# Will this change to a Trainium2 kernel pass its check?

The kernel runs 3 model parts in a row (cnx2, whispe, mpt1b) on the 8 cores of one Trainium2 chip. It is written with Tile and Bass and kept as a source tree under src/, which a build step joins into one file. The check builds it, runs it in the instruction-level simulator with the race detector on, and compares the outputs with a reference. The source before the change passes.

## The change

~~~diff
--- a/src/cnx2/grn.py
+++ b/src/cnx2/grn.py
@@ -14,7 +14,7 @@
     ps = k.bank(0, [P, 16], F32, "grn")
     k.pe.matmul(ps[0:1, 0:1], total, k.t("ones_f")[:, 0:1], start=True, stop=True)
     k.dve.tensor_copy(own, ps[0:1, 0:1])
-    x.direct("grn", every, every[:].unsqueeze(2), g, own, repeat="R p f -> S p R f")
+    x.gather(every[:].unsqueeze(2), own)
     k.dve.tensor_tensor(share, size, grn, MUL)
     fill()
     k.pe.matmul(ps[:, 8:16], k.t("ones_f")[0:1, :], every[:], start=True, stop=True)
--- a/src/common/arena.py
+++ b/src/common/arena.py
@@ -46,11 +46,12 @@
         return top
 class Arena:
     def __init__(self, plan, sbuf, psum):
-        self.plan, self.sbuf, self.psum, self.made = plan, sbuf, psum, {}
+        self.plan, self.sbuf, self.psum, self.made, self.by_tensor = plan, sbuf, psum, {}, {}
     def get(self, name):
         if name not in self.made:
             s = self.plan.specs[name]
-            self.made[name] = self.sbuf.tile(s.shape, s.dtype, name=name, offset=s.offset)
+            t = self.made[name] = self.sbuf.tile(s.shape, s.dtype, name=name, offset=s.offset)
+            self.by_tensor[t[:].tensor.name] = t
         return self.made[name]
     def bank(self, first, shape, dtype=mybir.dt.float32, name="ps"):
         return self.psum.tile(list(shape), dtype, name=f"{name}_b{first}", offset=first * BANK)
--- a/src/common/exchange.py
+++ b/src/common/exchange.py
@@ -1,7 +1,7 @@
 from src.common import deliver
 from src.common.state import BF, F32, P
 GROUPS = [list(range(8))]
-RING = 16
+RING, READS = 16, 4
 def plan(p):
     for c in range(2):
         p.add(f"rx_a{c}", [P, 3072], BF, "start", "end")
@@ -18,28 +18,29 @@
 BUFFERS = ("rx_a0", "rx_a1", "rx_b0", "rx_b1", "rx_c0", "rx_c1", "rx_grn", "rx_y0", "rx_mix", "rx_crit", "rx_n3", "rx_y1", "rx_mix3", "rx_y2")
 class Exchange:
     def __init__(self, k):
-        self.k, self.used = k, 0
-        self.block = k.tc.collective(replica_groups=GROUPS, shared_outs=[k.t(b)[:] for b in BUFFERS + deliver.BUFFERS], sems=RING)
+        self.k, self.used, self.handed = k, 0, 0
+        self.block = k.tc.collective(replica_groups=GROUPS, shared_outs=[k.t(b)[:] for b in BUFFERS + deliver.BUFFERS], sems=4)
+        self.landed = [k.tc.alloc_semaphore(f"landed_{i}") for i in range(RING)]
+        self.read = [k.tc.alloc_semaphore(f"read_{i}") for i in range(READS)]
     def __enter__(self):
         self.cc = self.block.__enter__()
         return self
     def __exit__(self, *e):
         return self.block.__exit__(*e)
     def slot(self):
+        self.handed += 1
+        return self.cc.sems[self.handed - 1]
+    def _send(self, out, in_, **pattern):
+        pool = self.k.pool
+        if self.used == 0:
+            self.cc.wait_entry_barrier(synchronizes=[out])
+        landed, read = self.landed[self.used % RING], self.read[self.used % READS]
         self.used += 1
-        return self.cc.sems[self.used % RING]
-    def _send(self, out, in_, **pattern):
-        sem = self.slot()
-        inc = self.cc.remote_dma_broadcast_einops(out, in_, remote_sem=sem, **pattern)
-        self.cc.wait_inc(sem, inc, acquire=[out])
-    def direct(self, name, out_tile, out, in_tile, in_, **pattern):
-        tc, pool = self.k.tc, self.k.pool
-        landed, read = tc.alloc_semaphore(f"{name}_landed"), tc.alloc_semaphore(f"{name}_read")
         done = {}
-        with tc.tile_critical(name=name, done=done):
+        with self.k.tc.tile_critical(name=f"exchange_{self.used}", done=done):
             send = pool.remote_dma_broadcast_einops(out, in_, remote_sem=landed, local_sem=read, **pattern)
-            done[(landed, send.ins.remote_sem_inc())] = [out_tile]
-            done[(read, pool.remote_dma_broadcast_local_sem_inc)] = [in_tile]
+            done[(landed, send.ins.remote_sem_inc())] = [self.k.tile_of(out)]
+            done[(read, pool.remote_dma_broadcast_local_sem_inc)] = [self.k.tile_of(in_)]
     def gather_groups(self, outs, own):
         for c, out in enumerate(outs):
             self.gather(out.rearrange("p r g t -> p r (g t)"), own[:, 4 * c : 4 * c + 4, :].rearrange("p g t -> p (g t)"))
--- a/src/common/state.py
+++ b/src/common/state.py
@@ -14,6 +14,8 @@
         self.pe, self.act, self.dve, self.pool, self.sp = self.nc.tensor, self.nc.scalar, self.nc.vector, self.nc.gpsimd, self.nc.sync
     def t(self, name):
         return self.arena.get(name)
+    def tile_of(self, ap):
+        return self.arena.by_tensor[ap.tensor.name]
     def bank(self, first, shape, dtype=F32, name="ps"):
         return self.arena.bank(first, shape, dtype, name)
 def whole(k, name, src):
--- a/src/mpt1b/plan.py
+++ b/src/mpt1b/plan.py
@@ -12,7 +12,7 @@
     for i, (loaded, begin, end) in enumerate(turned):
         p.add(f"m_k{i}", [P, CHUNKS // 4, RUN, E], BF, loaded, end)
         p.add(f"m_kT{i}", [E, PAIRS // 4, PAST], BF, begin, "scores")
-        p.add(f"m_v{i}", [P, CHUNKS // 4, RUN, E], BF, ("attn", "crit", "ffn", "ffn")[i], "mix")
+        p.add(f"m_v{i}", [P, CHUNKS // 4, RUN, E], BF, ("attn", "norm3", "norm3", "ffn")[i], "mix")
     p.add("m_slope", [PAIRS, 1], BF, "start", "norm1")
     p.add("m_nslope", [PAIRS, 1], F32, "start", "norm1")
     p.add("m_alibi", [PAIRS, PAST + 1], F32, "start", "scores")
--- a/src/schedule.py
+++ b/src/schedule.py
@@ -148,11 +148,10 @@
     x.scatter_tokens(k.t("rx_crit")[:], k.t("w_partc")[:])
     deliver.send(k, x, k.t("tx_1")[:], k.t("c_yt"), 2)
     y1c = wfinish.begin(k, (0, 1), 0, 8, k.t("pick_b")[:])
-    first = keys[24]("act")
-    k.stream.window("crit", mplan.value_loads(k, (1,)), first)
-    alternate(keys[25:])
+    alternate(keys[24:])
     consts.warm(k, 8, 7)
-    wfinish.crit_sums(k, y1c, k.t("rx_crit")[:])
+    last = wfinish.crit_sums(k, y1c, k.t("rx_crit")[:])
+    k.stream.window("crit", mplan.value_loads(k, (1, 2)), last)
     ffn.up(k, [0], h2T, [2])
     n = rows.normalize(k, "w_n3", y1c, slice(0, 8), 1e-5)
     ffn.up(k, [1], h2T, [3])
@@ -170,7 +169,7 @@
     deliver.store(k, k.t("tx_0")[:], k.t("c_y0"), 4, k.outs[0][:512, :], after=last)
     deliver.store(k, k.t("tx_1")[:], k.t("c_yt"), 2, k.outs[0][512:, :])
     first = mqkv.qkv(k, k.t("m_n3T"), 6)
-    k.stream.window("ffn", mplan.value_loads(k, (2, 3)) + mplan.project_loads(k), first)
+    k.stream.window("ffn", mplan.value_loads(k, (3,)) + mplan.project_loads(k), first)
     consts.table(k, EXP)
     def tiles(half, some):
         ffn.down(k, half, some, [i % 2 for i in some])
~~~

## Review

The diff replaces the send path in Exchange and drops its cc.wait_inc per send. Starting from the hunk in src/common/exchange.py: which tiles are shared, who calls slot and _send, and what lifetimes do the receive tiles have?

~~~text
$ cat -n src/common/exchange.py | sed -n '1,75p'
1	from src.common import deliver
2	from src.common.state import BF, F32, P
3	GROUPS = [list(range(8))]
4	RING = 16
5	def plan(p):
6	    for c in range(2):
7	        p.add(f"rx_a{c}", [P, 3072], BF, "start", "end")
8	        p.add(f"rx_b{c}", [P, 2048], BF, "start", "end")
9	        p.add(f"rx_c{c}", [P, 2048], BF, "start", "end")
10	    p.add("rx_grn", [1, 8], F32, "start", "end")
11	    p.add("rx_y0", [P, 1024], BF, "start", "end")
12	    p.add("rx_mix", [P, 8, P], BF, "start", "end")
13	    p.add("rx_crit", [P, 512], BF, "start", "end")
14	    p.add("rx_n3", [64, 1024], BF, "start", "end")
15	    p.add("rx_y1", [64, 1024], BF, "start", "end")
16	    p.add("rx_mix3", [P, 8, P], BF, "start", "end")
17	    p.add("rx_y2", [64, 8, 256], BF, "start", "end")
18	BUFFERS = ("rx_a0", "rx_a1", "rx_b0", "rx_b1", "rx_c0", "rx_c1", "rx_grn", "rx_y0", "rx_mix", "rx_crit", "rx_n3", "rx_y1", "rx_mix3", "rx_y2")
19	class Exchange:
20	    def __init__(self, k):
21	        self.k, self.used = k, 0
22	        self.block = k.tc.collective(replica_groups=GROUPS, shared_outs=[k.t(b)[:] for b in BUFFERS + deliver.BUFFERS], sems=RING)
23	    def __enter__(self):
24	        self.cc = self.block.__enter__()
25	        return self
26	    def __exit__(self, *e):
27	        return self.block.__exit__(*e)
28	    def slot(self):
29	        self.used += 1
30	        return self.cc.sems[self.used % RING]
31	    def _send(self, out, in_, **pattern):
32	        sem = self.slot()
33	        inc = self.cc.remote_dma_broadcast_einops(out, in_, remote_sem=sem, **pattern)
34	        self.cc.wait_inc(sem, inc, acquire=[out])
35	    def direct(self, name, out_tile, out, in_tile, in_, **pattern):
36	        tc, pool = self.k.tc, self.k.pool
37	        landed, read = tc.alloc_semaphore(f"{name}_landed"), tc.alloc_semaphore(f"{name}_read")
38	        done = {}
39	        with tc.tile_critical(name=name, done=done):
40	            send = pool.remote_dma_broadcast_einops(out, in_, remote_sem=landed, local_sem=read, **pattern)
41	            done[(landed, send.ins.remote_sem_inc())] = [out_tile]
42	            done[(read, pool.remote_dma_broadcast_local_sem_inc)] = [in_tile]
43	    def gather_groups(self, outs, own):
44	        for c, out in enumerate(outs):
45	            self.gather(out.rearrange("p r g t -> p r (g t)"), own[:, 4 * c : 4 * c + 4, :].rearrange("p g t -> p (g t)"))
46	    def gather(self, out, in_):
47	        self._send(out, in_, repeat="R p f -> S p R f")
48	    def scatter(self, out, in_):
49	        self._send(out, in_, rearrange="R p S f -> S p R f")
50	    def scatter_rows(self, out, in_):
51	        self._send(out, in_, rearrange="R (S q) f -> S (R q) f")
52	    def gather_rows(self, out, in_):
53	        self._send(out, in_, repeat="R q f -> S (R q) f")
54	    def scatter_tokens(self, out, in_):
55	        self._send(out, in_, rearrange="R (h S j) f -> S (R h j) f", sizes=dict(h=2, j=8))
~~~

The receive tiles in exchange.py lines 5-17 all live from start to end; slot returned a semaphore of a ring of 16, and now indexes 4. Following the hunk in src/schedule.py: what runs between the crit send and the moved value loads, and which sends come there?

~~~text
$ cat -n src/schedule.py | sed -n '110,189p'
110	        finish.sums(k, y0, half, recv[half])
111	    n = rows.normalize(k, "w_n1", y0, OWN, 1e-5)
112	    rows.turn(k, n, OWN, (0, 1), [(k.t("w_h1"), LOW)])
113	    h1T = chunks(k, "rx_a", 64)
114	    x.gather_groups(h1T, k.t("w_h1"))
115	    for half, ps in enumerate(y0):
116	        k.act.copy(k.t("c_y0")[OWN, 512 * half : 512 * half + 512], ps)
117	    for half in range(2):
118	        x.scatter_rows(flat(recvt[half]), flat(k.t(f"c_partt{half}")[:]))
119	    x.gather_rows(k.t("rx_y0")[:], k.t("c_y0")[64:80, :])
120	    alternate(keys[16:24])
121	    last = qkv.project(k, h1T)
122	    k.stream.window("attn", wplan.project_loads(k) + mplan.value_loads(k, (0,)), last)
123	    qkv.finish(k)
124	    qkv.turn_v(k, 5)
125	    deliver.send(k, x, k.t("tx_0")[:], k.t("c_y0"), 4)
126	    attn.attend(k)
127	    x.scatter(k.t("rx_mix")[:], k.t("w_mix")[:].rearrange("p s a t -> p s (a t)"))
128	    k.pool.tensor_copy(k.t("c_y0")[LOW, :], k.t("rx_y0")[LOW, :])
129	    consts.table(k, GELU)
130	    gains.bias(k, k.t("w_bup")[:], k.t("w_wup"), b_m, b_up, 7)
131	    x2 = oproj.begin(k, (0, 1))
132	    for step in gains.scale(k, k.t("w_wup"), g_m):
133	        step()
134	    first = oproj.project(k, x2, k.t("rx_mix"))
135	    k.stream.window("oproj", mplan.weight_loads(k), first)
136	    yt = finish.begin(k, slice(0, 32), (2, 3))
137	    for half in range(2):
138	        finish.sums(k, yt, half, recvt[half])
139	    n = rows.normalize(k, "w_n2", x2, slice(0, 128), 1e-5)
140	    for half in range(2):
141	        k.act.copy(k.t("c_yt")[64:96, 512 * half : 512 * half + 512], yt[half])
142	    rows.turn(k, n, slice(0, 128), (4, 5), [(k.t("w_h2o"), OWN), (k.t("w_h2c"), LOW)])
143	    h2T = chunks(k, "rx_b", 64)
144	    x.gather_groups(h2T, k.t("w_h2o"))
145	    ffn.up_crit(k, (2, 3))
146	    oproj.keep(k, x2)
147	    ffn.down_crit(k, 6)
148	    x.scatter_tokens(k.t("rx_crit")[:], k.t("w_partc")[:])
149	    deliver.send(k, x, k.t("tx_1")[:], k.t("c_yt"), 2)
150	    y1c = wfinish.begin(k, (0, 1), 0, 8, k.t("pick_b")[:])
151	    first = keys[24]("act")
152	    k.stream.window("crit", mplan.value_loads(k, (1,)), first)
153	    alternate(keys[25:])
154	    consts.warm(k, 8, 7)
155	    wfinish.crit_sums(k, y1c, k.t("rx_crit")[:])
156	    ffn.up(k, [0], h2T, [2])
157	    n = rows.normalize(k, "w_n3", y1c, slice(0, 8), 1e-5)
158	    ffn.up(k, [1], h2T, [3])
159	    x.gather_rows(k.t("rx_n3")[:], n)
160	    k.act.copy(k.t("w_y1c")[:, 0:512], y1c[0])
161	    k.dve.tensor_copy(k.t("w_y1c")[:, 512:1024], y1c[1])
162	    x.gather_rows(k.t("rx_y1")[:], k.t("w_y1c")[:])
163	    for step in mqkv.joins(k, top, bottom):
164	        step()
165	def last_part(k, x):
166	    h2T, recv = chunks(k, "rx_b", 64), halves_of(k, "rx_c")
167	    ffn.up(k, [2, 3], h2T, [0, 1])
168	    y1 = wfinish.begin(k, (2, 3), 64, 64, k.t("ident_f")[:, 64:])
169	    last = rows.turn(k, k.t("rx_n3")[:], LOW, (4, 5), [(k.t("m_n3T"), LOW)])
170	    deliver.store(k, k.t("tx_0")[:], k.t("c_y0"), 4, k.outs[0][:512, :], after=last)
171	    deliver.store(k, k.t("tx_1")[:], k.t("c_yt"), 2, k.outs[0][512:, :])
172	    first = mqkv.qkv(k, k.t("m_n3T"), 6)
173	    k.stream.window("ffn", mplan.value_loads(k, (2, 3)) + mplan.project_loads(k), first)
174	    consts.table(k, EXP)
175	    def tiles(half, some):
176	        ffn.down(k, half, some, [i % 2 for i in some])
177	        if some[-1] == 3:
178	            x.scatter_rows(flat(recv[half]), flat(k.t(f"w_part{half}")[:]))
179	    scores.scores(k, 4, 5, lambda quarter: tiles(0, [quarter]))
180	    scores.softmax(k, 4, lambda: tiles(1, range(4)))
181	    mix.mix(k, 6, 5)
182	    x.gather(k.t("rx_mix3")[:], k.t("m_mix")[:].rearrange("p h b -> p (h b)"))
183	    for half in range(2):
184	        finish.sums(k, y1, half, recv[half])
185	        at = slice(512 * half, 512 * half + 512)
186	        (k.dve.tensor_copy if half else k.act.copy)(k.t("w_y1")[OWN, at], y1[half])
187	        buf = halves_of(k, "rx_a")[half]
188	        deliver.send(k, x, buf, k.t("w_y1"), 4, at)
189	        deliver.store(k, buf, k.t("w_y1"), 4, k.outs[1][:, :], at)
~~~

exchange.py lines 28-55 define slot, direct and the senders. The question is which lines of src/ call slot, the gathers and scatters, direct, and window, and where semaphores are allocated.

~~~text
$ grep -rnE '\.slot\(|\.gather|\.scatter|\.direct\(|window\(|alloc_semaphore|deliver\.send|wait_inc|entry_barrier|cc\.' src
src/cnx2/grn.py:17:    x.direct("grn", every, every[:].unsqueeze(2), g, own, repeat="R p f -> S p R f")
src/schedule.py:53:    k.stream.window("front", cplan.front_loads(k) + cplan.up_loads(k) + mplan.key_loads(k, (0,)))
src/schedule.py:60:    k.stream.window("small", consts.loads(k) + cplan.residual_loads(k) + cplan.scale_loads(k) + [columns.copies(k, "wm", vectors)])
src/schedule.py:70:    x.gather_groups(chunks(k, "rx_a", 96), k.t("c_h"))
src/schedule.py:80:    k.stream.window("up", cplan.down_loads(k) + mplan.key_loads(k, (1, 2)) + wplan.forward_loads(k), consts.seen(k, k.t("rx_a1")))
src/schedule.py:92:    k.stream.window("down", wplan.attention_loads(k) + mplan.key_loads(k, (3,)), last)
src/schedule.py:95:        x.scatter_rows(flat(recv[half]), flat(k.t(f"c_part{half}")[:]))
src/schedule.py:114:    x.gather_groups(h1T, k.t("w_h1"))
src/schedule.py:118:        x.scatter_rows(flat(recvt[half]), flat(k.t(f"c_partt{half}")[:]))
src/schedule.py:119:    x.gather_rows(k.t("rx_y0")[:], k.t("c_y0")[64:80, :])
src/schedule.py:122:    k.stream.window("attn", wplan.project_loads(k) + mplan.value_loads(k, (0,)), last)
src/schedule.py:125:    deliver.send(k, x, k.t("tx_0")[:], k.t("c_y0"), 4)
src/schedule.py:127:    x.scatter(k.t("rx_mix")[:], k.t("w_mix")[:].rearrange("p s a t -> p s (a t)"))
src/schedule.py:135:    k.stream.window("oproj", mplan.weight_loads(k), first)
src/schedule.py:144:    x.gather_groups(h2T, k.t("w_h2o"))
src/schedule.py:148:    x.scatter_tokens(k.t("rx_crit")[:], k.t("w_partc")[:])
src/schedule.py:149:    deliver.send(k, x, k.t("tx_1")[:], k.t("c_yt"), 2)
src/schedule.py:152:    k.stream.window("crit", mplan.value_loads(k, (1,)), first)
src/schedule.py:159:    x.gather_rows(k.t("rx_n3")[:], n)
src/schedule.py:162:    x.gather_rows(k.t("rx_y1")[:], k.t("w_y1c")[:])
src/schedule.py:173:    k.stream.window("ffn", mplan.value_loads(k, (2, 3)) + mplan.project_loads(k), first)
src/schedule.py:178:            x.scatter_rows(flat(recv[half]), flat(k.t(f"w_part{half}")[:]))
src/schedule.py:182:    x.gather(k.t("rx_mix3")[:], k.t("m_mix")[:].rearrange("p h b -> p (h b)"))
src/schedule.py:188:        deliver.send(k, x, buf, k.t("w_y1"), 4, at)
src/schedule.py:191:    x.gather(k.t("rx_y2")[:], k.t("m_own")[:])
src/common/stream.py:8:        self.ring = [k.tc.alloc_semaphore(f"stream_{i}") for i in range(RING)]
src/common/stream.py:9:    def window(self, name, entries, after=None):
src/common/exchange.py:30:        return self.cc.sems[self.used % RING]
src/common/exchange.py:32:        sem = self.slot()
src/common/exchange.py:33:        inc = self.cc.remote_dma_broadcast_einops(out, in_, remote_sem=sem, **pattern)
src/common/exchange.py:34:        self.cc.wait_inc(sem, inc, acquire=[out])
src/common/exchange.py:37:        landed, read = tc.alloc_semaphore(f"{name}_landed"), tc.alloc_semaphore(f"{name}_read")
src/common/exchange.py:45:            self.gather(out.rearrange("p r g t -> p r (g t)"), own[:, 4 * c : 4 * c + 4, :].rearrange("p g t -> p (g t)"))
src/common/deliver.py:18:    cc, sem = x.cc, x.slot()
src/common/deliver.py:25:            cc.remote_dma_fused([bass.RemoteDMATransfer(pieces=pieces, dma_engine_mask=mask)])
src/common/deliver.py:27:            cc.wait_inc(sem, sum(engines(arm, s) for s in range(1, 8)), acquire=[buf])
src/common/pipeline.py:9:        new = lambda s, i: k.tc.alloc_semaphore(f"pipe_{s}{i}")
~~~

The grep shows x.slot called at deliver.py line 18 and deliver.send at schedule.py lines 125, 149 and 188, the last in a loop of two: four slots for four semaphores. Following line 18 of deliver.py: what does a delivery wait for and what does it still rely on?

~~~text
$ cat -n src/common/deliver.py | sed -n '1,50p'
1	from concourse import bass, mybir
2	from concourse.libnrt import get_dma_mask_from_physical, logical_to_physical_core_id
3	from src.common.state import BF, P
4	SYNC = mybir.DependencyInfo(mybir.DependencyClass.Sync, mybir.DependencyReason.DATA)
5	POOL, SP = mybir.EngineType.Pool, mybir.EngineType.SP
6	NODE_CORES = 128
7	def plan(p):
8	    p.add("tx_0", [P, 4, 1024], BF, "start", "end")
9	    p.add("tx_1", [P, 2, 1024], BF, "start", "end")
10	BUFFERS = ("tx_0", "tx_1")
11	def route(arm):
12	    first = logical_to_physical_core_id(arm.logical - arm.logical % 8)
13	    return first % 8, arm.pa.rid, get_dma_mask_from_physical(logical_to_physical_core_id(arm.logical), first)
14	def engines(arm, s):
15	    base = arm.logical - arm.logical % 8
16	    return bin(get_dma_mask_from_physical(logical_to_physical_core_id(base + s), logical_to_physical_core_id(base))).count("1")
17	def send(k, x, buf, y, n, at=slice(0, 1024)):
18	    cc, sem = x.cc, x.slot()
19	    for arm in k.tc.SwitchCoreId([POOL], n=NODE_CORES):
20	        r = arm.logical % 8
21	        if r:
22	            pid, rid, mask = route(arm)
23	            to = lambda i: bass.Dst(buf[16 * r : 16 * r + 16, i, :], rid=rid, pnc=pid, write_sem=sem.sem)
24	            pieces = [([bass.Src(y[64 + 16 * i : 80 + 16 * i, at])], [to(i)]) for i in range(n)]
25	            cc.remote_dma_fused([bass.RemoteDMATransfer(pieces=pieces, dma_engine_mask=mask)])
26	        else:
27	            cc.wait_inc(sem, sum(engines(arm, s) for s in range(1, 8)), acquire=[buf])
28	def store(k, buf, y, n, out, at=slice(0, 1024), after=None):
29	    for i in range(n):
30	        d = k.sp.dma_start(out[128 * i : 128 * i + 16, at], y[64 + 16 * i : 80 + 16 * i, at])
31	        if after is not None and i == 0:
32	            k.tc.add_manual_dep(d.ins, after.ins.name, SYNC, reason="a quiet time for the store")
33	    for arm in k.tc.SwitchCoreId([SP], n=NODE_CORES):
34	        if arm.logical % 8 == 0:
35	            k.sp.dma_start(out.rearrange("(i p) c -> p i c", p=P)[16:, :, at], buf[16:, :, :])
~~~

From schedule.py line 155, whose result the change hands to the crit window, and from the hunk's m_v tiles: what does crit_sums return, and which tiles end at crit, norm3 or ffn?

~~~text
$ grep -rnE 'def crit_sums|return .*(matmul|last)|"norm3"|"crit"|"ffn"|STAGES|PHASES' src
src/mpt1b/kcache.py:14:        return last
src/mpt1b/plan.py:6:    p.add("m_wraw", [P, 3, 2, G, COLS], BF, "oproj", "norm3")
src/mpt1b/plan.py:7:    p.add("m_w", [P, G, 3, COLS], BF, "crit", "qkv3")
src/mpt1b/plan.py:8:    p.add("m_wtmp", [P, 2, 3, COLS], F32, "crit", "norm3")
src/mpt1b/plan.py:9:    p.add("m_top", [P, G], F32, "crit", "norm3")
src/mpt1b/plan.py:11:    turned = (("start", "norm0", "norm0"), ("up", "grn", "grn"), ("up", "turn", "turn"), ("down", "crit", "crit"))
src/mpt1b/plan.py:15:        p.add(f"m_v{i}", [P, CHUNKS // 4, RUN, E], BF, ("attn", "crit", "ffn", "ffn")[i], "mix")
src/cnx2/grn.py:31:    return last
src/schedule.py:14:STAGES = (
src/schedule.py:20:    p = Plan(STAGES)
src/schedule.py:27:    columns.plan(p, "wm", wplan.WIDTHS + mplan.WIDTHS, "norm3")
src/schedule.py:49:    return last
src/schedule.py:152:    k.stream.window("crit", mplan.value_loads(k, (1,)), first)
src/schedule.py:173:    k.stream.window("ffn", mplan.value_loads(k, (2, 3)) + mplan.project_loads(k), first)
src/common/arena.py:14:        return self.first <= other.last and other.first <= self.last
src/common/rows.py:31:    return last
src/whispe/plan.py:8:    p.add("w_wup", [P, G, HID], BF, "up", "ffn")
src/whispe/plan.py:11:    p.add("w_bup", [P, F], F32, "start", "ffn")
src/whispe/plan.py:24:    p.add("w_x2", [P, C], F32, "crit", "end")
src/whispe/plan.py:26:    p.add("w_h2c", [P, G, OWN], BF, "norm2", "crit")
src/whispe/plan.py:27:    p.add("w_h2o", [P, G, OWN], BF, "norm2", "ffn")
src/whispe/plan.py:28:    p.add("w_hidc", [P, F, OWN], BF, "crit", "crit")
src/whispe/plan.py:29:    p.add("w_partc", [P, 512], BF, "crit", "norm3")
src/whispe/plan.py:30:    p.add("w_y1c", [8, C], BF, "norm3", "end")
src/whispe/plan.py:31:    rows.plan(p, "w_n3", "norm3", "norm3")
src/whispe/plan.py:32:    p.add("w_hid", [P, F, T], BF, "norm3", "mix")
src/whispe/finish.py:11:def crit_sums(k, halves, recv):
src/whispe/finish.py:14:    return last
~~~

deliver.py lines 23-27 show one core waiting for increments of the other cores, on a semaphore from slot. crit_sums is in src/whispe/finish.py and returns last at line 14. From the sends at schedule.py lines 70, 95 and 118: which receive tiles are used again, who reads them between, and what is STAGES?

~~~text
$ cat -n src/schedule.py | sed -n '12,91p'
12	from src.whispe import finish as wfinish
13	from src.whispe import plan as wplan
14	STAGES = (
15	    "start conv norm0 up grn down tail norm1 turn qkv attn oproj norm2 crit norm3 ffn qkv3 scores softmax mix oproj3 end"
16	).split()
17	OWN, LOW = slice(64, 128), slice(0, 64)
18	EXP, GELU = mybir.ActivationFunctionType.Exp, mybir.ActivationFunctionType.Gelu_apprx_tanh
19	def plan_all():
20	    p = Plan(STAGES)
21	    consts.plan(p)
22	    exchange.plan(p)
23	    deliver.plan(p)
24	    cplan.plan(p)
25	    wplan.plan(p)
26	    mplan.plan(p)
27	    columns.plan(p, "wm", wplan.WIDTHS + mplan.WIDTHS, "norm3")
28	    return p
29	def run(tc, ins, outs):
30	    plan = plan_all()
31	    print("SBUF bytes a partition:", plan.place())
32	    with tc.sbuf_pool(name="arena", bufs=1) as sbuf, tc.psum_pool(name="banks", bufs=1) as psum:
33	        k = Ctx(tc, ins, outs, Arena(plan, sbuf, psum))
34	        with exchange.Exchange(k) as x, tc.manual_schedule():
35	            keys = kcache.turns(k, (4, 5))
36	            front(k, x)
37	            y0 = first_layer(k, x, keys)
38	            second_layer(k, x, y0, keys)
39	            last_part(k, x)
40	def chunks(k, name, n):
41	    return [k.t(f"{name}{c}")[:, : 32 * n].rearrange("p (r g t) -> p r g t", r=8, g=4) for c in range(2)]
42	def halves_of(k, name, tiles=4):
43	    return [k.t(f"{name}{h}")[:, : 512 * tiles].rearrange("p (i c) -> p i c", i=tiles) for h in range(2)]
44	def flat(ap):
45	    return ap.rearrange("p i c -> p (i c)")
46	def alternate(steps):
47	    for i, step in enumerate(steps):
48	        last = step("dve" if i % 2 else "act")
49	    return last
50	def front(k, x):
51	    k.act.dma_start(k.t("c_taps")[:], cplan.taps(k))
52	    k.pid = k.sp.partition_id()
53	    k.stream.window("front", cplan.front_loads(k) + cplan.up_loads(k) + mplan.key_loads(k, (0,)))
54	    consts.make(k)
55	    conv.offsets(k)
56	    consts.warm(k, 14, 6)
57	    columns.load(k, "cv", cplan.vectors(k), k.act)
58	    kcache.slopes(k, k.act)
59	    vectors = wplan.vectors(k) + mplan.vectors(k)
60	    k.stream.window("small", consts.loads(k) + cplan.residual_loads(k) + cplan.scale_loads(k) + [columns.copies(k, "wm", vectors)])
61	    diagonals = conv.diagonals(k)
62	    next(diagonals)
63	    conv.selection(k)
64	    conv.turn(k)
65	    next(diagonals, None)
66	    consts.make_rest(k)
67	    halves = conv.convolve(k)
68	    n = rows.normalize(k, "c_n", halves, slice(0, 96), 1e-6)
69	    rows.turn(k, n, slice(0, 96), (4, 5), [(k.t("c_h"), slice(0, 96))], runs=True)
70	    x.gather_groups(chunks(k, "rx_a", 96), k.t("c_h"))
71	    c_ga, c_ba, c_bup, _ = columns.parts(k, "cv", cplan.WIDTHS)
72	    gains.bias(k, k.t("c_bup")[:], k.t("c_wup"), c_ba, c_bup, 6)
73	    for step in gains.scale(k, k.t("c_wup"), c_ga):
74	        step()
75	    consts.table(k, GELU)
76	def first_layer(k, x, keys):
77	    alternate(keys[:8])
78	    hT = chunks(k, "rx_a", 96)
79	    up.wave(k, 0, hT)
80	    k.stream.window("up", cplan.down_loads(k) + mplan.key_loads(k, (1, 2)) + wplan.forward_loads(k), consts.seen(k, k.t("rx_a1")))
81	    finish.bias_rows(k)
82	    grn.sizes(k, slice(0, 2))
83	    up.wave(k, 1, hT)
84	    consts.table(k, EXP)
85	    def meanwhile():
86	        for step in keys[8:16]:
87	            step("act")
88	        for step in down.fold_scale(k):
89	            step()
90	    last = grn.scale(k, x, columns.parts(k, "cv", cplan.WIDTHS)[3], meanwhile)
91	    recv = halves_of(k, "rx_b")
~~~

From exchange.py line 39, tile_critical with done is now under every gather and scatter. Where in lib/concourse are tile_critical, done, wait_entry_barrier and the semaphore bookkeeping defined?

~~~text
$ grep -rnE 'def tile_critical|def wait_entry_barrier|def wait_inc|def alloc_semaphore|def collective|done: |def remote_dma_broadcast_einops|done\b.*(reuse|wait|lazy)' lib/concourse
(library or docs, not printed)
~~~

STAGES at schedule.py lines 14-16 puts norm3 after crit. The grep in lib pointed to tile_critical at tile_rust.pyi line 849 and alloc_semaphore at line 734. From exchange.py lines 39-42: what does a done entry promise, and may a semaphore be reused while an older send is unawaited?

~~~text
$ cat -n lib/concourse/tile_rust.pyi | sed -n '846,924p'
(library or docs, not printed)
~~~

The first _send of the change calls wait_entry_barrier with only its own out tile, and the lib grep pointed to tile.py line 1200. Following the diff's call: does that wait keep later sends to other tiles behind the barrier?

~~~text
$ cat -n lib/concourse/tile.py | sed -n '1200,1260p'
(library or docs, not printed)
~~~

The stub gives only the signature of done, so reuse of a semaphore is not shown. tile.py lines 1200-1209 show the entry wait as a wait on the Pool queue, issued if this collective's barrier wait is still to be made in the current basic block; uses of the named APs that come later are ordered behind it, though the barrier may cover no more than neighbouring cores. Following done in exchange.py lines 39-42: what do the docs say of done entries and of a semaphore used by several blocks?

~~~text
$ grep -rnE 'done=|done\[|`done`|tile_critical.*(done|semaphore)|same semaphore' docs
(library or docs, not printed)
~~~

The grep pointed to 02-tile.md lines 118-160: values in done count from a section's entry and sections may share a semaphore. What does that page demand of sharing sections, such as order between two sends on one landed or read semaphore, and increments from peers?

~~~text
$ cat -n docs/trainium-docs/programming-models/02-tile.md | sed -n '134,164p'
(library or docs, not printed)
~~~

02-tile.md lines 153-157 answer in part, for sections with done: Tile orders an instruction of the body after what came before on its own tensors, a remote DMA after what came before on all tensors of the body, and an increment of a listed semaphore after the count of the section before; they do not speak of increments from peers. w_h2c and w_hidc end at crit (whispe/plan.py lines 26 and 28), so m_v1 and m_v2 may take their bytes. Do the functions called at schedule.py lines 145-147 and 156 finish with those tiles before the moved window?

~~~text
$ cat -n src/whispe/ffn.py | sed -n '1,50p'
1	from concourse import mybir
2	from src.common.pipeline import Job
3	from src.common.state import F32, P
4	from src.whispe.config import F, G, T
5	GELU = mybir.ActivationFunctionType.Gelu_apprx_tanh
6	def up_crit(k, banks):
7	    w, h, hid = k.t("w_wup"), k.t("w_h2c"), k.t("w_hidc")
8	    for f in range(F):
9	        ps = k.bank(banks[f % 2], [P, 64], F32, "upc")
10	        for g in range(G):
11	            k.pe.matmul(ps[:], w[:, g, f::F], h[:, g, :], start=g == 0, stop=g == G - 1)
12	        k.act.activation(hid[:, f, :], ps[:], GELU, bias=k.t("w_bup")[:, f : f + 1])
13	def down_crit(k, bank):
14	    w, hid = k.t("w_wdn"), k.t("w_hidc")
15	    ps = k.bank(bank, [P, 512], F32, "downc")
16	    for f in range(F):
17	        for h in range(2):
18	            k.pe.matmul(ps[64 * h : 64 * h + 64, :], hid[:, f, :], w[:, f, 512 * h : 512 * h + 512], start=f == 0, stop=f == F - 1)
19	    k.dve.tensor_copy(k.t("w_partc")[:], ps[:])
20	def up(k, tiles, h2T, banks):
21	    w, hid, b = k.t("w_wup"), k.t("w_hid"), k.t("w_bup")
22	    groups = []
23	    for n, f in enumerate(tiles):
24	        def fill(banks, f=f):
25	            for g in range(G):
26	                rhs = h2T[g // 4][:, :, g % 4, :].rearrange("p r (i q) -> p i r q", q=16)
27	                last = k.pe.matmul(banks[0], w[:, g, f::F], rhs, start=g == 0, stop=g == G - 1)
28	            yield last
29	        drain = lambda ps, f=f: k.act.activation(hid[:, f, :], ps, GELU, bias=b[:, f : f + 1])
30	        groups.append((fill, [Job(banks[n % len(banks)], [P, T], ("act", drain), [hid, b])]))
31	    return k.pipes.run("ffn_up", groups, [w, k.t("rx_b0"), k.t("rx_b1")])
32	def down(k, half, tiles, banks):
33	    w, hid, part = k.t("w_wdn"), k.t("w_hid"), k.t(f"w_part{half}")
34	    groups = []
35	    for n, i in enumerate(tiles):
36	        def fill(banks, i=i):
37	            for f in range(F):
38	                last = k.pe.matmul(banks[0], hid[:, f, i * P : (i + 1) * P], w[:, f, half * 512 : half * 512 + 512], start=f == 0, stop=f == F - 1)
39	            yield last
40	        drain = lambda ps, i=i: k.act.copy(part[:, i, :], ps)
41	        groups.append((fill, [Job(banks[n % len(banks)], [P, 512], ("act", drain), [part])]))
42	    return k.pipes.run("ffn_down", groups, [w, hid])
~~~

ffn.py lines 11 and 18 show the PE reads of w_h2c and w_hidc, both in calls traced at schedule.py lines 145 and 147, ahead of the moved window. No hazard was seen to fire; the placement of the larger norm3 set and the loader in stream.py were not read and stay open. Does the changed kernel pass the check?

## Verdict

1. The change turns every gather and scatter into a section with done, on 16 landed and 4 read semaphores, keeps 4 collective semaphores for deliver, and loads m_v1 and m_v2 after crit_sums.
2. Before, _send announced its arrivals with cc.wait_inc and acquire=[out] (exchange.py 34), and only grn's send went through direct. Now done lists the out and in tiles of each of these sends. With done, 02-tile.md 157 has an increment of a listed semaphore wait for the full count of the section before, but does not speak of peers.
3. Peers reusing a landed semaphore: counting sends in schedule.py, w_part0 is send 16 and meets landed_0 of rx_a0. It needs h2T from each core (line 144), which follows rx_mix (127) and h1T (114), hence that core's earlier waits. Likely safe.
4. Overwriting rx_b: a peer's h2T needs this core's w_mix (127), traced after finish.sums of y0 (110). Likely safe.
5. deliver.send takes slots at 125, 149 and twice at 188: four for four semaphores, with wait_inc kept (deliver.py 27).
6. Entry barrier: the wait stands on the Pool queue (tile.py 1200-1209) before the first send; that later sends stay behind it is likely, by manual_schedule.
7. Memory: w_h2c and w_hidc end at crit, and their PE reads (ffn.py 11, 18) precede the moved window. w_partc lives into norm3, so it shares no bytes with m_v1 or m_v2.
8. Open, and weighing most: whether norm3 holds m_v2 beside m_wraw and w_hid, since the sizes were not read, and the queue order in stream.py. Likely both hold.

Forecast: passes.

## The check

~~~text
tile_stack_cnx2_whispe_mpt1b.py: 34 modules, 1215 lines
Relative error of output 0 in the simulator: 2.846e-03
Relative error of output 1 in the simulator: 4.496e-03
Relative error of output 2 in the simulator: 5.552e-03
1 passed
~~~

## What the pass rests on

The check passed, so the 16 landed semaphores sufficed. 02-tile.md line 157 holds a core's own next increment until the previous count is complete, but its text names no hold on peers. Is that order missing, so that a ring of one semaphore fails?

With RING = 16 in exchange.py, sends fewer than 16 apart use different landed semaphores. Each count is fed by all eight cores, and the wait of a core's Pool engine for its own previous count holds its own next send, not directly that of a peer. With one semaphore, rx_a0 and rx_a1 (schedule.py line 70) share it: a peer that has seen its own rx_a0 count complete may send rx_a1 while a third core's rx_a0 piece has not reached this core. The wait for rx_a0 could then be met by increments of rx_a1, so the race detector should report a semaphore race.

~~~diff
--- a/src/common/exchange.py
+++ b/src/common/exchange.py
@@ -1,7 +1,7 @@
 from src.common import deliver
 from src.common.state import BF, F32, P
 GROUPS = [list(range(8))]
-RING, READS = 16, 4
+RING, READS = 1, 4
 def plan(p):
     for c in range(2):
         p.add(f"rx_a{c}", [P, 3072], BF, "start", "end")
~~~

The build should succeed, and the race detector should stop the run with a SemaphoreRace on landed_0, where increments of the rx_a1 send from a peer are not ordered with a wait for rx_a0.

~~~text
tile_stack_cnx2_whispe_mpt1b.py: 34 modules, 1215 lines
E   concourse.bass_interp.WorkerRaceCondition: Worker process crashed during simulation: 1 (exit code 1), 2 (exit code 1), 3 (exit code 1), 4 (exit code 1), 5 (exit code 1), 6 (exit code 1), 7 (exit code 1), 8 (exit code 1)
E   Worker 1 raised bass_rust.SemaphoreRace: core 6 (I-344) increments semaphore 117:landed_0 from 18 to 20 and is ordered neither after PE (I-6806)'s wait for it >= 16 nor after core 4 (I-339) (incremented it to 2), core 6 (I-339) (incremented it to 4), core 3 (I-339) (incremented it to 6), core 0 (I-339) (incremented it to 8), core 7 (I-339) (incremented it to 10), core 5 (I-339) (incremented it to 12), core 1 (I-339) (incremented it to 14), core 2 (I-339) (incremented it to 16), which that wait counted: on hardware it may land first and be what that wait saw instead.
E   (The other workers' errors are in this exception's `raised`, and on stderr.)
1 failed
~~~

## Why

In src/common/exchange.py the change gives each gather and scatter a landed semaphore from a ring of 16, so the sends of rx_a0 and rx_a1 (src/schedule.py line 70) count on different ones. With RING = 1 both count on landed_0, and the run failed: in worker 1's SemaphoreRace, core 6's increment from 18 to 20 was ordered neither after PE's wait for 16 nor after the increments which that wait counted. The runs isolate neither 16 as the needed size nor the four read semaphores, the entry barrier or the moved value loads. In these runs, the check passed where the sends of rx_a0 and rx_a1 counted on different semaphores, and failed where all gathers and scatters shared one landed semaphore.

Read before the verdict: src/common/exchange.py:1-75, src/schedule.py:110-189, src/common/deliver.py:1-50, src/schedule.py:12-91, lib/concourse/tile_rust.pyi:846-924, lib/concourse/tile.py:1200-1260, docs/trainium-docs/programming-models/02-tile.md:134-164, src/whispe/ffn.py:1-50.
